# Will this change to a Trainium2 kernel pass its check?

The kernel runs 4 model parts in a row (deberta, vae, musicgen, opt350) on the 8 cores of one Trainium2 chip. It is written with Tile and Bass and kept as a source tree under src/, which a build step joins into one file. The check builds it, runs it in the instruction-level simulator with the race detector on, and compares the outputs with a reference. The source before the change passes.

## The change

~~~diff
--- a/src/common/norms.py
+++ b/src/common/norms.py
@@ -45,29 +45,38 @@
         self.env, self.x, self.tiles, self.n, self.eps, self.c, self.w = env, x, tiles, n, eps, c, w
     def _spread(self, v):
         return v.unsqueeze(1).to_broadcast([128, self.tiles, self.n])
+    def cast(self):
+        self.env.nc.scalar.copy(out=self.w[:], in_=self.x[:])
     def center(self):
         env, nc, n = self.env, self.env.nc, self.n
-        nc.scalar.copy(out=self.w[:], in_=self.x[:])
-        ps = env.banks("a")[:, :n]
+        ps = env.banks("m")[:, :n]
         for k in range(self.tiles):
             nc.tensor.matmul(ps, lhsT=env.consts.ones[:], rhs=self.w[:, k, :], start=k == 0, stop=k == self.tiles - 1)
         mean = env.small((n,), F32, "cn_mean")
         nc.vector.tensor_scalar_mul(mean[:], ps, 1.0 / (128 * self.tiles))
         nc.vector.tensor_tensor(out=self.c[:], in0=self.x[:], in1=self._spread(mean[:]), op=ALU.subtract)
         nc.vector.tensor_mul(out=self.w[:], in0=self.c[:], in1=self.c[:])
-    def scale(self, gain, bias, out):
+    def _each(self, v):
+        return v.unsqueeze(2).to_broadcast([128, self.tiles, self.n])
+    def root(self, gain):
         env, nc, n = self.env, self.env.nc, self.n
-        each = lambda v: v.unsqueeze(2).to_broadcast([128, self.tiles, n])
-        ps = env.banks("a")[:n, 0:1]
+        ps = env.banks("m")[:n, 0:1]
         for k in range(self.tiles):
             nc.tensor.matmul(ps, lhsT=self.w[:, k, :], rhs=env.consts.ones[:, 0:1], start=k == 0, stop=k == self.tiles - 1)
-        v, diag = env.small((1,), F32, "cn_v")[:n], env.small((n,), F32, "cn_diag")[:n]
+        v, self.diag = env.small((1,), F32, "cn_v")[:n], env.small((n,), F32, "cn_diag")[:n]
         nc.vector.tensor_scalar(out=v, in0=ps, scalar1=1.0 / (128 * self.tiles), scalar2=self.eps, op0=ALU.mult, op1=ALU.add)
         rsqrt(env, v, 1)
-        nc.vector.tensor_mul(out=self.c[:], in0=self.c[:], in1=each(gain))
-        nc.vector.tensor_scalar_mul(diag, env.consts.identf[:n, :n], v)
-        ps = env.banks("a")[:, :n]
-        nc.tensor.matmul(ps, lhsT=env.consts.onesf[:n, :], rhs=diag, start=True, stop=True)
+        nc.vector.tensor_mul(out=self.c[:], in0=self.c[:], in1=self._each(gain))
+        nc.vector.tensor_scalar_mul(self.diag, env.consts.identf[:n, :n], v)
+    def scale(self, bias, out):
+        env, nc, n = self.env, self.env.nc, self.n
+        ps = env.banks("m")[:, :n]
+        nc.tensor.matmul(ps, lhsT=env.consts.onesf[:n, :], rhs=self.diag, start=True, stop=True)
         nc.vector.tensor_mul(out=self.c[:], in0=self.c[:], in1=self._spread(ps))
-        nc.vector.tensor_add(out=out, in0=self.c[:], in1=each(bias))
+        nc.vector.tensor_add(out=out, in0=self.c[:], in1=self._each(bias))
+    def run(self, gain, bias, out):
+        self.cast()
+        self.center()
+        self.root(gain)
+        self.scale(bias, out)
 
--- a/src/deberta/attention.py
+++ b/src/deberta/attention.py
@@ -102,9 +102,10 @@
             then()
         return store
     def store_b(ps):
-        src = forwards(ps[E:128, 0:512])
-        nc.vector.tensor_scalar_mul(send[E:128, 0:4, :], src, col(EVEN, E, 128))
-        nc.scalar.activation(out=send[E:128, 4:8, :], in_=src, func=ACT.Copy, scale=col(ODD, E, 128))
+        t = env.arena("d_qtmp")[:].rearrange("p (s t) -> p s t", s=4)[E:128]
+        nc.scalar.copy(out=t, in_=forwards(ps[E:128, 0:512]))
+        for half, mask in ((0, EVEN), (1, ODD)):
+            nc.gpsimd.tensor_scalar_mul(send[E:128, 4 * half : 4 * half + 4, :], t, col(mask, E, 128))
     def store_rest(ps):
         rows = lambda lo, hi, first, n: send_rest[lo:hi, first : first + n, :].rearrange("p s t -> p (s t)").rearrange("p (a b) -> p a b", b=128)
         nc.scalar.copy(out=rows(0, E, 0, 8), in_=forwards(ps[0:E, 0:256]))
--- a/src/deberta/mlp.py
+++ b/src/deberta/mlp.py
@@ -7,7 +7,7 @@
     def __init__(self, env, w, cols, vectors):
         self.env, self.w, self.cols, self.vectors = env, w, cols, vectors
         self.buf = lambda name: env.arena("dm_" + name)
-    def _product(self, terms, bias):
+    def _product(self, terms, bias, fill=lambda n: None):
         nc, one = self.env.nc, self.env.consts.row
         self.z, self.stats = [], RowStats(self.env, 128, 2)
         for h, at in enumerate(HALVES):
@@ -17,6 +17,8 @@
             for i, (lhs, rhs, col) in enumerate(mine):
                 out = ps[:, :384] if col is None else ps[:, col - at.start : col - at.start + 128]
                 nc.tensor.matmul(out, lhsT=lhs, rhs=rhs if col is not None else rhs[:, at], start=False, stop=i == len(mine) - 1)
+                if i % 6 == 5:
+                    fill(1)
             self.z.append(ps[:, :384])
             self.stats.add(h, ps[:, :384])
     def _normalize(self):
@@ -39,10 +41,10 @@
                     nc.tensor.matmul(ps[:, i * 128 : (i + 1) * 128], lhsT=self.w["up"][:, k, 128 * f : 128 * (f + 1)], rhs=self.x1t[:, k, :], start=k == 0, stop=k == KD - 1)
             for i, f in enumerate(range(f0, f0 + PER)):
                 nc.scalar.activation(out=self.hid[:, f, :], in_=ps[:, i * 128 : (i + 1) * 128], func=ACT.Gelu_apprx_tanh, bias=self.cols["b_up"][:, f : f + 1], scale=1.0)
-    def down(self):
+    def down(self, fill):
         terms = [(self.x1t[:, k, :], self.env.consts.ident[:], 128 * k) for k in range(KD)]
         terms += [(self.hid[:, k, :], self.w["down"][:, k, :], None) for k in range(KF)]
-        self._product(terms, 1)
+        self._product(terms, 1, fill)
         self._normalize()
     def result(self, out, ready):
         env, nc = self.env, self.env.nc
--- a/src/deberta/rest.py
+++ b/src/deberta/rest.py
@@ -13,14 +13,18 @@
         self.env.nc.vector.tensor_add(out=z[:], in0=ps[:, : KD * N].rearrange("p (k t) -> p k t", k=KD), in1=b)
     def _norm(self, z, which, out):
         norm = ColumnNorm(self.env, z, KD, N, EPS, self.buf("c"), self.buf("w"))
+        norm.cast()
+        yield ANY
         norm.center()
         yield ANY
-        norm.scale(self.cols[f"g_{which}"], self.cols[f"b_{which}"], out[:])
+        norm.root(self.cols[f"g_{which}"])
+        yield ANY
+        norm.scale(self.cols[f"b_{which}"], out[:])
     def _product(self, ps, j, terms):
         for i, (lhs, rhs) in enumerate(terms):
             self.env.nc.tensor.matmul(ps[:, N * j : N * (j + 1)], lhsT=lhs, rhs=rhs, start=i == 0, stop=i == len(terms) - 1)
     def attention_output(self, mix, x):
-        w, ident, ps = self.w["wo"], self.env.consts.ident, self.env.banks("r")
+        w, ident, ps = self.w["wo"], self.env.consts.ident, self.env.banks("m")
         for j in range(KD):
             if j % 2 == 0:
                 yield PE
--- a/src/opt350/layer.py
+++ b/src/opt350/layer.py
@@ -31,8 +31,7 @@
         nc.vector.tensor_add(out=z[:], in0=ps, in1=x[:])
         nc.vector.tensor_add(out=z[:], in0=z[:], in1=spread(self.v[bias], KD))
         n = ColumnNorm(self.env, z, KD, B, EPS, self.buf("c"), self.buf("w"))
-        n.center()
-        n.scale(self.v[f"g_{norm}"], self.v[f"b_{norm}"], out[:])
+        n.run(self.v[f"g_{norm}"], self.v[f"b_{norm}"], out[:])
     def attention(self, y2):
         env, nc = self.env, self.env.nc
         self.xt, got = self.buf("xT"), self.buf("all")
--- a/src/schedule.py
+++ b/src/schedule.py
@@ -57,8 +57,9 @@
     d.main.up()
     rest = Filler(env.tc)
     rest.add(d.rest.attention_output(d.mix_rest, d.own_rest))
+    d.main.down(rest.step)
     rest.drain()
-    d.main.down()
+    v.w.turn()
     v.share_first(d.main.t, d.cols["g_m"], d.cols["b_m"])
     rest.add(d.rest.mlp())
     d.main.result(v.xh[:, :, HALO : HALO + OWN], KC)
--- a/src/vae/layer.py
+++ b/src/vae/layer.py
@@ -15,7 +15,6 @@
     def prepare(self):
         env = self.env
         self.groups = Groups(env)
-        self.w.turn()
         self.edges, self.got = env.arena("v_edges"), env.arena("v_got1")
         env.nc.gpsimd.memset(self.edges[0:4, :], 0.0)
         self.x = Exchange(env, [self.got[:8], self.edges[0:4, :]], sems=2)
~~~

## Review

The diff moves v.w.turn() out of prepare in src/vae/layer.py and puts d.main.down(rest.step) before rest.drain() in src/schedule.py. What does the schedule do around that hunk?

~~~text
$ cat -n src/schedule.py | sed -n '1,80p'
1	from concourse.bass import MemoryType
2	from src.common.arena import Arena, Banks
3	from src.common.consts import Consts, buffers
4	from src.common.stream import Stream
5	from src.common.weave import Filler
6	from src.deberta import layer as deberta
7	from src.deberta.config import MAIN0, T
8	from src.deberta.plan import BUFFERS as DEBERTA
9	from src.musicgen import layer as musicgen
10	from src.musicgen.plan import BUFFERS as MUSICGEN
11	from src.opt350 import layer as opt350
12	from src.opt350.plan import BUFFERS as OPT350
13	from src.stages import STAGES
14	from src.vae import layer as vae
15	from src.vae.config import HALO, KC, OWN
16	from src.vae.plan import BUFFERS as VAE
17	SMALL_SLOTS = 4
18	ARENA_BYTES = 188 * 1024
19	ROLES = {
20	    "t": (0, 1, 2),
21	    "o": (2, 1, 1),
22	    "sb": (3, 1, 1),
23	    "sa": (4, 2, 2),
24	    "a": (2, 1, 2),
25	    "g": (2, 1, 1),
26	    "r": (3, 1, 1),
27	    "m": (4, 1, 4),
28	    "w": (4, 1, 4),
29	}
30	def run_all(env):
31	    tc = env.tc
32	    with (
33	        tc.tile_pool(name="small", bufs=SMALL_SLOTS) as small,
34	        tc.tile_pool(name="arena", bufs=1) as arena,
35	        tc.tile_pool(name="banks", bufs=1, space=MemoryType.PSUM) as banks,
36	        tc.manual_schedule(),
37	    ):
38	        env.small_pool = small
39	        env.arena = Arena(env, arena, [*buffers(STAGES[0], STAGES[-1]), *DEBERTA, *VAE, *MUSICGEN, *OPT350], STAGES, ARENA_BYTES)
40	        env.banks = Banks(banks, ROLES)
41	        stages(env)
42	def stages(env):
43	    d, v, m, o = deberta.Layer(env), vae.Layer(env), musicgen.Layer(env), opt350.Layer(env)
44	    env.stream = Stream(env)
45	    d.load_first()
46	    env.consts = Consts(env)
47	    env.consts.warm(env, 8)
48	    hold = env.stream.hold
49	    d.project()
50	    d.attend()
51	    hold(d.mix_main[:])
52	    v.w.convs()
53	    v.w.projections()
54	    m.weights.outputs()
55	    d.main.attention_output(d.mix_main, d.own_main)
56	    v.prepare()
57	    d.main.up()
58	    rest = Filler(env.tc)
59	    rest.add(d.rest.attention_output(d.mix_rest, d.own_rest))
60	    rest.drain()
61	    d.main.down()
62	    v.share_first(d.main.t, d.cols["g_m"], d.cols["b_m"])
63	    rest.add(d.rest.mlp())
64	    d.main.result(v.xh[:, :, HALO : HALO + OWN], KC)
65	    rest.step(2)
66	    hold(v.got[:8])
67	    m.weights.source()
68	    v.first(rest.step)
69	    rest.step(2)
70	    hold(v.got[:8])
71	    m.weights.projections()
72	    v.second(rest.step)
73	    rest.add(v.w.turn_keys(), first=True)
74	    rest.step(5)
75	    hold(v.all[:])
76	    m.weights.mlp()
77	    o.weights.early()
78	    y0_main = d.collect(d.main)
79	    v.attention(rest.step)
80	    m.take(v.odd_rows)
~~~

The schedule puts the filler's drain at line 60 before d.main.down() at 61, v.prepare() at 56, and banks come from ROLES, where "m" is (4, 1, 4). Filler.step itself is not shown there. How does Banks, imported at line 2, turn a ROLES triple into banks and slots?

~~~text
$ cat -n src/common/arena.py | sed -n '1,80p'
1	from concourse import mybir
2	from src.common.env import F32
3	ALIGN = 32
4	class Buf:
5	    def __init__(self, name, cols, dtype, first, last, bufs=1):
6	        self.name, self.cols, self.dtype, self.bufs = name, tuple(cols), dtype, bufs
7	        self.first, self.last = first, last
8	        n = mybir.dt.size(dtype)
9	        for c in self.cols:
10	            n *= c
11	        self.slot = -(-n // ALIGN) * ALIGN
12	        self.size = self.slot * bufs
13	def place(bufs, stages, limit):
14	    at = {s: i for i, s in enumerate(stages)}
15	    span = {b.name: (at[b.first], at[b.last]) for b in bufs}
16	    assert len(span) == len(bufs), "two buffers share a name"
17	    order = sorted(bufs, key=lambda b: (-(b.size * (1 + span[b.name][1] - span[b.name][0])), -b.size, b.name))
18	    placed, offsets = [], {}
19	    for b in order:
20	        lo, hi = span[b.name]
21	        busy = sorted((o, o + n) for o, n, l, h in placed if l <= hi and lo <= h)
22	        offset = 0
23	        for a, z in busy:
24	            if a - offset >= b.size:
25	                break
26	            offset = max(offset, z)
27	        assert offset + b.size <= limit, f"no room for {b.name}: {b.size} bytes from {offset}, limit {limit}"
28	        placed.append((offset, b.size, lo, hi))
29	        offsets[b.name] = offset
30	    return offsets
31	def peaks(bufs, stages):
32	    at = {s: i for i, s in enumerate(stages)}
33	    return {s: sum(b.size for b in bufs if at[b.first] <= i <= at[b.last]) for i, s in enumerate(stages)}
34	class Arena:
35	    def __init__(self, env, pool, bufs, stages, limit):
36	        self.pool, self.env = pool, env
37	        self.bufs = {b.name: b for b in bufs}
38	        self.offsets = place(bufs, stages, limit)
39	        self.top = max(self.offsets[b.name] + b.size for b in bufs)
40	    def __call__(self, name):
41	        b = self.bufs[name]
42	        return self.pool.tile([128, *b.cols], b.dtype, name=name, offset=self.offsets[name], bufs=b.bufs)
43	class Banks:
44	    BANK = 2048
45	    def __init__(self, pool, roles):
46	        self.pool, self.roles = pool, roles
47	    def __call__(self, role, dtype=F32, cols=None):
48	        first, width, slots = self.roles[role]
49	        cols = cols or width * self.BANK // mybir.dt.size(dtype)
50	        return self.pool.tile([128, cols], dtype, name=f"ps_{role}", tag=f"ps_{role}", offset=first * self.BANK, bufs=slots)
~~~

Lines 5 and 58 of src/schedule.py name Filler from src/common/weave.py, whose step is now handed to d.main.down as fill. What does step(n) do, and does it respect the ANY and PE tags of the yields in src/deberta/rest.py?

~~~text
$ cat -n src/common/weave.py | sed -n '1,60p'
1	PE, ANY = "pe", "any"
2	class Filler:
3	    def __init__(self, tc):
4	        self.tc, self.queue, self.kind = tc, [], None
5	    def add(self, pieces, first=False):
6	        self.queue.insert(0 if first else len(self.queue), [pieces, next(pieces)])
7	    def step(self, n=1, kind=ANY):
8	        self.tc.no_sync_barrier()
9	        while n > 0 and self.queue and (kind == ANY or self.queue[0][1] == PE):
10	            n -= 1
11	            self.queue[0][1] = next(self.queue[0][0], None)
12	            if self.queue[0][1] is None:
13	                self.queue.pop(0)
14	        self.tc.no_sync_barrier()
15	    def drain(self):
16	        self.step(1 << 30)
~~~

Banks places each role at first times 2048 with the given number of slots, so by ROLES "m" rotates over banks 4 to 7 and "a" over 2 and 3. Filler.step ignores tags when kind is ANY, places a no_sync_barrier on each side and advances up to n pieces. In src/deberta/mlp.py, from the diff, which bank does _product hold while fill runs, and how many fills occur?

~~~text
$ cat -n src/deberta/mlp.py | sed -n '1,62p'
1	from src.common.env import ACT, BF
2	from src.common.norms import RowStats, gained_transpose, normalize_halves
3	from src.deberta.config import D, EPS, KD, KF
4	HALVES = (slice(0, 384), slice(384, 768))
5	PER = 4
6	class Main:
7	    def __init__(self, env, w, cols, vectors):
8	        self.env, self.w, self.cols, self.vectors = env, w, cols, vectors
9	        self.buf = lambda name: env.arena("dm_" + name)
10	    def _product(self, terms, bias):
11	        nc, one = self.env.nc, self.env.consts.row
12	        self.z, self.stats = [], RowStats(self.env, 128, 2)
13	        for h, at in enumerate(HALVES):
14	            ps = self.env.banks("a")
15	            nc.tensor.matmul(ps[:, :384], lhsT=one[0:1, :], rhs=self.vectors[0:1, bias, at], start=True, stop=False)
16	            mine = [t for t in terms if t[2] is None or at.start <= t[2] < at.stop]
17	            for i, (lhs, rhs, col) in enumerate(mine):
18	                out = ps[:, :384] if col is None else ps[:, col - at.start : col - at.start + 128]
19	                nc.tensor.matmul(out, lhsT=lhs, rhs=rhs if col is not None else rhs[:, at], start=False, stop=i == len(mine) - 1)
20	            self.z.append(ps[:, :384])
21	            self.stats.add(h, ps[:, :384])
22	    def _normalize(self):
23	        mean, rs = self.stats.finish(EPS)
24	        self.t = self.buf("t")
25	        normalize_halves(self.env, self.z, mean, rs, [self.t[:, at] for at in HALVES])
26	    def attention_output(self, mix, x):
27	        terms = [(self.env.consts.ident[:], x[:], None), *((mix[:, r, :], self.w["wo"][:, r, :], None) for r in range(8))]
28	        self._product(terms, 0)
29	        self._normalize()
30	        self.x1t = self.buf("x1T")
31	        gained_transpose(self.env, self.t, 128, KD, self.cols["g_a"], self.cols["b_a"], self.x1t)
32	    def up(self):
33	        nc = self.env.nc
34	        self.hid = self.buf("hid")
35	        for f0 in range(0, KF, PER):
36	            ps = self.env.banks("m")
37	            for i, f in enumerate(range(f0, f0 + PER)):
38	                for k in range(KD):
39	                    nc.tensor.matmul(ps[:, i * 128 : (i + 1) * 128], lhsT=self.w["up"][:, k, 128 * f : 128 * (f + 1)], rhs=self.x1t[:, k, :], start=k == 0, stop=k == KD - 1)
40	            for i, f in enumerate(range(f0, f0 + PER)):
41	                nc.scalar.activation(out=self.hid[:, f, :], in_=ps[:, i * 128 : (i + 1) * 128], func=ACT.Gelu_apprx_tanh, bias=self.cols["b_up"][:, f : f + 1], scale=1.0)
42	    def down(self):
43	        terms = [(self.x1t[:, k, :], self.env.consts.ident[:], 128 * k) for k in range(KD)]
44	        terms += [(self.hid[:, k, :], self.w["down"][:, k, :], None) for k in range(KF)]
45	        self._product(terms, 1)
46	        self._normalize()
47	    def result(self, out, ready):
48	        env, nc = self.env, self.env.nc
49	        gained_transpose(env, self.t[:, 128 * ready :], 128, KD - ready, self.cols["g_m"][:, ready:], self.cols["b_m"][:, ready:], out[:, ready:])
50	        ps = env.banks("t", BF, D)
51	        for k in range(KD):
52	            nc.tensor.transpose(ps[:, 128 * k : 128 * (k + 1)], out[:, k, :], env.consts.ident[:])
53	        self.y = self.buf("y")
54	        nc.scalar.copy(out=self.y[:], in_=ps[:])
~~~

_product holds one "a" bank, 2 or 3 by ROLES, per half and, after the change, calls fill at every sixth term of a half while that accumulation is open; the lines do not print KF and KD. Hazards so far: filler tiles that share banks or small slots with the open half, v.w.turn() moved later, and d_qtmp reuse. In src/deberta/rest.py, from the diff, which tiles and banks do the filler pieces take?

~~~text
$ cat -n src/deberta/rest.py | sed -n '1,62p'
1	from src.common.env import ACT, ALU, BF
2	from src.common.norms import ColumnNorm
3	from src.common.weave import ANY, PE
4	from src.deberta.config import D, EPS, KD, KF, OWN_REST
5	N = OWN_REST
6	def at(j):
7	    return slice(128 * j, 128 * (j + 1))
8	class Rest:
9	    def __init__(self, env, w, cols):
10	        self.env, self.w, self.cols, self.buf = env, w, cols, lambda n: env.arena(f"dr_{n}")
11	    def _evacuate(self, ps, z, bias):
12	        b = self.cols[bias].unsqueeze(2).to_broadcast([128, KD, N])
13	        self.env.nc.vector.tensor_add(out=z[:], in0=ps[:, : KD * N].rearrange("p (k t) -> p k t", k=KD), in1=b)
14	    def _norm(self, z, which, out):
15	        norm = ColumnNorm(self.env, z, KD, N, EPS, self.buf("c"), self.buf("w"))
16	        norm.center()
17	        yield ANY
18	        norm.scale(self.cols[f"g_{which}"], self.cols[f"b_{which}"], out[:])
19	    def _product(self, ps, j, terms):
20	        for i, (lhs, rhs) in enumerate(terms):
21	            self.env.nc.tensor.matmul(ps[:, N * j : N * (j + 1)], lhsT=lhs, rhs=rhs, start=i == 0, stop=i == len(terms) - 1)
22	    def attention_output(self, mix, x):
23	        w, ident, ps = self.w["wo"], self.env.consts.ident, self.env.banks("r")
24	        for j in range(KD):
25	            if j % 2 == 0:
26	                yield PE
27	            self._product(ps, j, [(x[:N, at(j)], ident[:N, :N]), *((w[:, r, at(j)], mix[:, r, :]) for r in range(8))])
28	        yield ANY
29	        z, self.x1 = self.buf("z"), self.buf("x1T")
30	        self._evacuate(ps, z, "b_o")
31	        yield from self._norm(z, "a", self.x1)
32	    def mlp(self):
33	        env, nc, x1, hid = self.env, self.env.nc, self.x1, self.buf("hid")
34	        for f0 in range(0, KF, 4):
35	            yield PE
36	            ps = env.banks("m")
37	            for i in range(4):
38	                for k in range(KD):
39	                    nc.tensor.matmul(ps[:, N * i : N * (i + 1)], lhsT=self.w["up"][:, k, at(f0 + i)], rhs=x1[:, k, :], start=k == 0, stop=k == KD - 1)
40	            for i in range(4):
41	                f = f0 + i
42	                nc.scalar.activation(out=hid[:, f, :], in_=ps[:, N * i : N * (i + 1)], func=ACT.Gelu_apprx_tanh, bias=self.cols["b_up"][:, f : f + 1], scale=1.0)
43	        ps = env.banks("r")
44	        for j in range(KD):
45	            yield PE
46	            self._product(ps, j, [(env.consts.ident[:], x1[:, j, :]), *((self.w["down"][:, k, at(j)], hid[:, k, :]) for k in range(KF))])
47	        yield ANY
48	        z, yt = self.buf("z"), self.buf("yT")
49	        self._evacuate(ps, z, "b_down")
50	        yield from self._norm(z, "m", yt)
51	        yield ANY
52	        ps = env.banks("t", BF, D)
53	        for k in range(KD):
54	            nc.tensor.transpose(ps[:N, at(k)], yt[:, k, :], env.consts.ident[:])
55	        self.y = self.buf("y")
56	        nc.vector.tensor_copy(out=self.y[:N, :], in_=ps[:N, :])
~~~

Rest.attention_output takes its bank before the first yield and uses w["wo"], mix and x at three PE pieces, then dr_z, dr_x1T, dr_c and dr_w. These accesses now lie inside down(), so wo, mix_rest and own_rest live longer. In src/deberta/plan.py, imported by src/schedule.py line 8, which stages bound those buffers and d_qtmp?

~~~text
$ cat -n src/deberta/plan.py | sed -n '1,75p'
1	from src.common.arena import Buf
2	from src.common.env import BF, F32
3	from src.deberta.config import D, KD, KF, OWN_MAIN, OWN_REST, RT, T
4	from src.deberta.inputs import WA, WB, WR
5	BUFFERS = [
6	    Buf("d_x", (2, D), BF, "d_in", "d_in", 6),
7	    Buf("d_xT", (KD, T), BF, "d_in", "d_att"),
8	    *(Buf(f"d_w{n}", (KD, 192), BF, "d_in", "d_in") for n in "kv"),
9	    Buf("d_wq", (KD, 192), BF, "d_in", "d_att"),
10	    Buf("d_vec1", (128,), BF, "d_in", "d_in"),
11	    Buf("d_vec1T", (2,), F32, "d_in", "d_in"),
12	    Buf("d_bv", (128,), BF, "d_in", "d_in"),
13	    Buf("d_qtmp", (512,), F32, "d_in", "d_att"),
14	    Buf("d_neg", (1,), F32, "d_in", "d_att"),
15	    Buf("d_pick", (2,), F32, "d_in", "d_att"),
16	    Buf("d_kT", (T,), BF, "d_in", "d_att"),
17	    Buf("d_qa", (T,), BF, "d_in", "d_att"),
18	    Buf("d_qb", (640,), BF, "d_in", "d_att"),
19	    Buf("d_v", (RT, 2, 65), BF, "d_in", "d_att"),
20	    *(Buf(f"d_bias_{n}", (w,), BF, "d_in", "d_att") for n, w in (("a", WA), ("b", WB), ("r", WR))),
21	    Buf("d_s", (T,), F32, "d_att", "d_att", 2),
22	    Buf("d_p", (T,), BF, "d_att", "d_att", 2),
23	    Buf("d_pT", (T,), BF, "d_att", "d_att", 2),
24	    Buf("d_mixn", (4, 64), BF, "d_att", "d_att", 2),
25	    Buf("d_send", (8, OWN_MAIN), BF, "d_att", "d_att"),
26	    Buf("d_send_rest", (8, OWN_REST), BF, "d_att", "d_att"),
27	    Buf("d_mix", (8, OWN_MAIN), BF, "d_att", "d_mlp"),
28	    Buf("d_mix_rest", (8, OWN_REST), BF, "d_att", "d_mlp"),
29	    Buf("d_own", (D,), BF, "d_in", "d_mlp"),
30	    Buf("d_own_rest", (D,), BF, "d_in", "d_mlp"),
31	    Buf("d_wo", (8, D), BF, "d_in", "d_mlp"),
32	    Buf("d_up", (KD, KF * 128), BF, "d_in", "v2"),
33	    Buf("d_down", (KF, D), BF, "d_in", "v3"),
34	    Buf("d_vec2", (128,), BF, "d_in", "d_att"),
35	    Buf("d_vec2T", (60,), F32, "d_att", "v3"),
36	    Buf("d_rows", (2, D), BF, "d_in", "d_mlp"),
37	    Buf("dm_t", (D,), BF, "d_mlp", "v1"),
38	    Buf("dm_x1T", (KD, OWN_MAIN), BF, "d_mlp", "d_mlp"),
39	    Buf("dm_hid", (KF, OWN_MAIN), BF, "d_mlp", "d_mlp"),
40	    Buf("dm_y", (D,), BF, "v1", "v3"),
41	    *(Buf(f"dr_{n}", (KD, OWN_REST), t, "d_mlp", "v3") for n, t in (("z", F32), ("c", F32), ("w", BF), ("x1T", BF), ("yT", BF))),
42	    Buf("dr_hid", (KF, OWN_REST), BF, "v1", "v3"),
43	    Buf("dr_y", (D,), BF, "v2", "m1"),
44	]
~~~

src/deberta/plan.py keeps wo, mix_rest, own_rest, dm_x1T and dm_hid to d_mlp, d_qtmp to d_att, and dr_z, dr_c, dr_w, dr_x1T and dr_yT from d_mlp to v3. The moved v.w.turn() comes from the diff's hunk on src/vae/layer.py. Where are turn, the users of the banks roles m, w, sa, a, o and g, and the env.small helper written in src?

~~~text
$ grep -rnE 'def (turn|small|turn_keys|share_first)\b|banks\("(m|w|sa|a|o|g)"|\.turn\(|d_qtmp|^STAGES' src
src/opt350/layer.py:16:        self.v.turn()
src/opt350/layer.py:25:        ps = self.env.banks("a")
src/opt350/attention.py:33:    ps = env.banks("m")
src/opt350/attention.py:40:    s = env.banks("a")
src/opt350/attention.py:52:    tp = env.banks("a")
src/opt350/attention.py:56:    o = env.banks("m")
src/opt350/attention.py:61:    pl = env.banks("a")
src/stages.py:1:STAGES = ("d_in", "d_att", "d_mlp", "v1", "v2", "v3", "m1", "m2", "m3", "o1", "o2")
src/deberta/layer.py:40:        self.heads.turn()
src/deberta/mlp.py:14:            ps = self.env.banks("a")
src/deberta/mlp.py:36:            ps = self.env.banks("m")
src/deberta/project.py:11:    ps = env.banks("m")
src/deberta/project.py:28:        self.a, self.b, self.t = env.arena("d_qa"), env.arena("d_qb"), env.arena("d_qtmp")
src/deberta/project.py:62:        ps = self.env.banks("m")
src/deberta/plan.py:13:    Buf("d_qtmp", (512,), F32, "d_in", "d_att"),
src/deberta/rest.py:36:            ps = env.banks("m")
src/deberta/attention.py:32:    def turn(self, u, lo, hi, ps=None):
src/deberta/attention.py:39:            self.acc = self.env.banks("o")
src/deberta/attention.py:74:                early = self.turn(now, 0, SPLIT, bank)
src/deberta/attention.py:90:                now.late = self.turn(now, SPLIT, RT)
src/musicgen/layer.py:24:        self.weights.cols.turn()
src/musicgen/layer.py:52:        banks = [env.banks("a") for _ in HALVES]
src/musicgen/layer.py:90:            ps = env.banks("m")
src/vae/layer.py:18:        self.w.turn()
src/vae/layer.py:27:    def share_first(self, t, gain, bias):
src/vae/groups.py:25:        ps = env.banks("g")
src/vae/groups.py:38:        ps = env.banks("g")
src/vae/conv.py:3:    banks = [env.banks("m") for _ in range(KC)]
src/vae/attention.py:38:        ps = env.banks("m")
src/vae/attention.py:50:    nc, ident, pt, o = env.nc, env.consts.ident, env.arena("v_pT"), env.banks("g")
src/vae/weights.py:21:    def turn_keys(self):
src/vae/weights.py:30:    def turn(self):
src/vae/weights.py:31:        self.cols.turn()
src/common/products.py:10:    ps = ps if ps is not None else env.banks("m")[:, :n]
src/common/products.py:15:    ps = ps if ps is not None else env.banks("m")[:n, : cols.stop - cols.start]
src/common/products.py:20:    ps = env.banks("m")[:, :cols]
src/common/stream.py:40:    def turn(self):
src/common/consts.py:45:        ps = env.banks("w")
src/common/env.py:18:    def small(self, cols, dtype, name):
src/common/heads.py:12:        lo, ps = slice(E * h, E * (h + 1)), env.banks("m")
(44 lines in all)
~~~

The grep showed turn in src/vae/weights.py:30 calling self.cols.turn(), defined at src/common/stream.py:40, and src/vae/conv.py:3 taking KC "m" banks at once, while the diff's norm now takes "m" too. In src/vae/layer.py, from the diff, what do prepare, share_first, first and second need from the turned columns, and where does fill run?

~~~text
$ cat -n src/vae/layer.py | sed -n '1,80p'
1	from src.common.consts import LEFT_OK, RIGHT_OK
2	from src.common.env import ACT, ALU, BF, F32
3	from src.common.exchange import Collect, Exchange
4	from src.common.norms import gained_transpose
5	from src.common.weave import PE
6	from src.vae.attention import attend, queries, transposed_product, turn_rows, weights
7	from src.vae.config import C, HALO, KC, OWN
8	from src.vae.conv import convolve
9	from src.vae.groups import Groups, Silu
10	from src.vae.weights import Weights
11	class Layer:
12	    def __init__(self, env):
13	        self.env = env
14	        self.w = Weights(env)
15	    def prepare(self):
16	        env = self.env
17	        self.groups = Groups(env)
18	        self.w.turn()
19	        self.edges, self.got = env.arena("v_edges"), env.arena("v_got1")
20	        env.nc.gpsimd.memset(self.edges[0:4, :], 0.0)
21	        self.x = Exchange(env, [self.got[:8], self.edges[0:4, :]], sems=2)
22	        self.ends = (env.consts.col(LEFT_OK), env.consts.col(RIGHT_OK))
23	    def _share(self, x, n, slot=0):
24	        out = self.env.arena(f"v_out{n}")
25	        self.groups.moments(x, out)
26	        self.x.gather(self.got[:8], out[:8, :], slot)
27	    def share_first(self, t, gain, bias):
28	        env = self.env
29	        self.gain, self.bias = gain, bias
30	        self.xh = env.arena("v_xh")
31	        self.own = self.xh[:, 0:KC, HALO : HALO + OWN]
32	        self.x.neighbours(self.edges[0:4, :], t[0:2, 0:C], t[OWN - 2 : OWN, 0:C], 1)
33	        gained_transpose(env, t, OWN, KC, gain, bias, self.own)
34	        self._share(self.own, 1)
35	        self.x.close()
36	    def _halo(self):
37	        env, nc = self.env, self.env.nc
38	        ps = env.banks("t", BF, 4 * KC)
39	        for k in range(KC):
40	            nc.tensor.transpose(ps[:, 4 * k : 4 * (k + 1)], self.edges[0:4, 128 * k : 128 * (k + 1)], env.consts.ident[:4, :4])
41	        m = env.small((KC, 4), F32, "halo")
42	        spread = lambda v, n: v[:, 0:KC].unsqueeze(2).to_broadcast([128, KC, n])
43	        nc.vector.tensor_mul(out=m[:], in0=ps[:].rearrange("p (k c) -> p k c", c=4), in1=spread(self.gain, 4))
44	        for src, at in ((0, 0), (2, OWN + HALO)):
45	            nc.vector.tensor_add(out=self.xh[:, 0:KC, at : at + 2], in0=m[:, :, src : src + 2], in1=spread(self.bias, 2))
46	    def first(self, fill):
47	        env, nc, half = self.env, self.env.nc, self.w.half
48	        self._halo()
49	        a, b = self.groups.scale_shift(self.got, half["g_r1"], half["b_r1"])
50	        fill(1, PE)
51	        self.got = env.arena("v_got2")
52	        self.x = Exchange(env, [self.got[:8]])
53	        self.y = env.arena("v_y1")
54	        silu = Silu(env, self.xh[:, 0:KC], a, b, env.arena("v_h1"), OWN + 4)
55	        env.consts.warm(env, 4)
56	        silu.start(2, self.ends)
57	        convolve(env, self.w.taps[0], silu, OWN + 2, lambda o, ps: nc.scalar.activation(out=self.y[:, o, :], in_=ps, func=ACT.Identity, bias=self.w.first[:, o : o + 1], scale=1.0))
58	        self._share(self.y[:, :, 1 : 1 + OWN], 2)
59	        self.x.close()
60	    def second(self, fill):
61	        env, nc, c, half = self.env, self.env.nc, self.w.cols, self.w.half
62	        a, b = self.groups.scale_shift(self.got, half["g_r2"], half["b_r2"])
63	        fill(1, PE)
64	        self.got, self.all = env.arena("v_got3"), env.arena("v_all")
65	        self.x = Exchange(env, [self.got[:8], self.all[:]], sems=3)
66	        self.x2, xb = env.arena("v_x2"), env.arena("v_x2b")
67	        silu = Silu(env, self.y, a, b, env.arena("v_h2"), OWN + 2)
68	        env.consts.warm(env, 4)
69	        silu.start(1, self.ends)
70	        nc.scalar.preload_act_table(ACT.Exp)
71	        def evacuate(o, ps):
72	            nc.vector.scalar_tensor_tensor(out=self.x2[:, o, :], in0=ps, scalar=c["b_c2c"][:, o : o + 1], in1=self.own[:, o, :], op0=ALU.add, op1=ALU.add)
73	            nc.scalar.copy(out=xb[:, o, :], in_=self.x2[:, o, :])
74	        convolve(env, self.w.taps[1], silu, OWN, evacuate)
75	        halves = [(self.all[:, i].rearrange("p r k t -> p r (k t)"), xb[:, 2 * i : 2 * i + 2, :].rearrange("p k t -> p (k t)")) for i in range(2)]
76	        self.x.gather(*halves[0], 1)
77	        self._share(self.x2, 3)
78	        self.x.gather(*halves[1], 2)
79	        self.x.close()
80	    def attention(self, fill):
~~~

share_first is the first method after the moved turn and reads no w.cols itself; first and second read w.half, w.first and w.cols, and fill runs at lines 50 and 63, before convolve. The diff adds two yields to each norm, and rest.mlp() takes the norm's "m" banks at a later step. In src/schedule.py, after line 80, is the filler drained before its result is collected, and what runs around those steps?

~~~text
$ cat -n src/schedule.py | sed -n '78,125p'
78	    y0_main = d.collect(d.main)
79	    v.attention(rest.step)
80	    m.take(v.odd_rows)
81	    rest.drain()
82	    v.all_rows()
83	    y0_main.store()
84	    m.source()
85	    hold(m.got[:])
86	    o.weights.output()
87	    m.self_attention(9)
88	    y0_rest = d.collect(d.rest)
89	    hold(m.all[:])
90	    o.weights.mlp()
91	    m.cross_attention(9)
92	    y0_rest.store()
93	    y1_all = v.collect()
94	    m.mlp_first()
95	    o.keys()
96	    y1_all.store()
97	    y2 = m.mlp_second()
98	    o.attention(y2)
99	    m.store()
100	    o.mlp()
~~~

rest.drain() at line 81 comes before d.collect(d.rest) at line 88, so the added yields leave no piece behind. That closes the piece count; the banks in that window stay open. Next is v.w.turn(), now after down(): src/vae/weights.py:30, found by the earlier grep. Which tiles does it read and write, and does anything between the old and new place need them?

~~~text
$ cat -n src/vae/weights.py | sed -n '1,60p'
1	from src.common.env import BF
2	from src.common.stream import Columns, rows_first
3	from src.common.weave import ANY
4	from src.vae.config import C, KC
5	VECTORS = ("g_r1", "b_r1", "b_c1c", "time", "g_r2", "b_r2", "b_c2c", "g_at", "b_at", "b_q", "b_v", "b_o")
6	class Weights:
7	    def __init__(self, env):
8	        self.env, self.ins = env, env.layer_inputs("vae_")
9	    def convs(self):
10	        env, ins = self.env, self.ins
11	        load = lambda c, j: rows_first(env, f"v_w_c{c}_{j}", ins[f"w_c{c}"][j])
12	        self.taps = [[load(1, j) for j in range(3)]]
13	        self.cols = Columns(env, "v_vec", 52)
14	        for n in VECTORS:
15	            self.cols.add(n, ins[n][0] if n == "time" else ins[n])
16	        self.cols.load()
17	        self.taps.append([load(2, j) for j in range(3)])
18	    def projections(self):
19	        env, ins = self.env, self.ins
20	        self.w = {n: rows_first(env, f"v_w_{n}", ins[f"w_{n}"]) for n in "kqvo"}
21	    def turn_keys(self):
22	        env, t = self.env, self.env.arena("v_w_kT")
23	        for e in range(KC):
24	            yield ANY
25	            ps = env.banks("t", BF, C)
26	            for k in range(KC):
27	                env.nc.tensor.transpose(ps[:, 128 * k : 128 * (k + 1)], self.w["k"][:, k, 128 * e : 128 * (e + 1)], env.consts.ident[:])
28	            env.nc.vector.tensor_copy(out=t[:, e, :], in_=ps[:])
29	        self.w["kT"] = t
30	    def turn(self):
31	        self.cols.turn()
32	        t, self.half = self.env.arena("v_half"), {}
33	        for i, n in enumerate(("g_r1", "b_r1", "g_r2", "b_r2")):
34	            self.half[n] = t[:, KC * i : KC * (i + 1)]
35	            self.env.nc.vector.tensor_scalar_mul(self.half[n], self.cols[n], 0.5)
36	        self.first = self.env.arena("v_first")
37	        self.env.nc.vector.tensor_add(out=self.first[:], in0=self.cols["b_c1c"], in1=self.cols["time"])
~~~

turn() calls self.cols.turn() on the columns loaded by convs(), a body not yet read, and then writes v_half and v_first; share_first and down, as read, name neither, so the new place precedes the reads in first and second. Still open: the small-pool slots held over fill, the d_qtmp reuse, and the banks in v.attention. Which lines allocate small tiles, call fill, or use the query tile self.t and store_b?

~~~text
$ grep -rnE 'small\(.*"(cn|rs|mv|st|ln|row|mean|rt|hl)|small_pool|fill\(|self\.t\[|store_b|store_rest|Buf\("v_(vec|half|first)|\bstats = |bn_stats|self\.small|small\(\(' src
src/opt350/attention.py:21:    odd = env.small((1,), F32, "o_odd")[:BH]
src/opt350/attention.py:43:    low = env.small((1,), F32, "o_low")[:BH]
src/opt350/attention.py:46:    total = env.small((1,), F32, "o_total")[:BH]
src/opt350/attention.py:48:    inv = env.small((1,), F32, "o_inv")[:BH]
src/deberta/mlp.py:12:        self.z, self.stats = [], RowStats(self.env, 128, 2)
src/deberta/mlp.py:25:        normalize_halves(self.env, self.z, mean, rs, [self.t[:, at] for at in HALVES])
src/deberta/mlp.py:49:        gained_transpose(env, self.t[:, 128 * ready :], 128, KD - ready, self.cols["g_m"][:, ready:], self.cols["b_m"][:, ready:], out[:, ready:])
src/deberta/project.py:23:        self.env.nc.scalar.activation(out=self.t[:, lo : lo + n], in_=ps[:, :n], func=ACT.Identity, bias=self.bias, scale=1.0)
src/deberta/project.py:38:        t = self.t[E:128, : ps.shape[1]].rearrange("p (a b) -> p a b", b=128)
src/deberta/attention.py:23:            m = env.small((1,), F32, "row_min")
src/deberta/attention.py:46:        inv = env.small((4,), F32, "row_inv")
src/deberta/attention.py:104:    def store_b(ps):
src/deberta/attention.py:108:    def store_rest(ps):
src/deberta/attention.py:116:    return [(a[0:4], store_a(0)), (b, store_b), (a[4:8], store_a(4, sent)), ([*rest, Unit(1, q.b[:, 512:640], tr[:, 0:T])], store_rest)]
src/musicgen/layer.py:56:        y, stats = self.buf(name), RowStats(env, T, 2)
src/musicgen/layer.py:67:        stats = RowStats(env, T, 1)
src/vae/layer.py:41:        m = env.small((KC, 4), F32, "halo")
src/vae/layer.py:50:        fill(1, PE)
src/vae/layer.py:63:        fill(1, PE)
src/vae/layer.py:94:        fill(2, PE)
src/vae/groups.py:16:        st, mv = env.small((KC, 6), F32, "gn_st"), env.arena("v_moments")
src/vae/groups.py:19:            nc.vector.bn_stats(out=st[:, k, :], in_=x[:, k, :])
src/vae/groups.py:22:        sq = env.small((KC, 1), F32, "gn_sq")
src/vae/groups.py:30:        total = env.small((KC, 2), F32, "gn_total")[:8]
src/vae/groups.py:33:        t = env.small((KC,), F32, "gn_t")[:8]
src/vae/groups.py:41:        a, b = env.small((KC,), F32, "gn_a"), env.small((KC,), F32, "gn_b")
src/vae/plan.py:5:    Buf("v_vec", (128,), BF, "d_att", "d_mlp"),
src/vae/plan.py:6:    Buf("v_vecT", (52,), F32, "d_mlp", "v3"),
src/vae/plan.py:11:    Buf("v_half", (4 * KC,), F32, "d_mlp", "v3"),
src/vae/plan.py:12:    Buf("v_first", (KC,), F32, "d_mlp", "v3"),
src/vae/attention.py:14:    neg = env.small((KC,), F32, "v_nega")
src/vae/attention.py:35:    low = env.small((2,), F32, "v_low")
src/vae/attention.py:43:    lowest = env.small((1,), F32, "v_lowest")
src/vae/attention.py:45:    p, total = env.arena("v_p"), env.small((2,), F32, "v_total")
src/vae/attention.py:58:    inv = env.small((1,), F32, "v_inv")
src/schedule.py:38:        env.small_pool = small
src/common/stream.py:45:        env.nc.vector.tensor_copy(out=self.t[:, :n], in_=ps[:, :n])
src/common/stream.py:48:        return self.t[:, lo : lo + n]
src/common/env.py:15:        self.arena = self.banks = self.consts = self.small_pool = None
src/common/env.py:19:        return self.small_pool.tile([128, *cols], dtype, name=name)
(49 lines in all)
~~~

Small tiles are tagged by their own names, v_vec lives to d_mlp, and project.py:38 uses the query tile self.t; the full lifetime of v_edges and v_got1, now allocated before turn() reads v_vec, was not shown. In what order do store_b's writes to send and its sending stand?

~~~text
$ grep -rnE 'Buf\(f?"v_(edges|got|out|w_|xh)|\*\(Buf\(f"v_|banks\("t"|\bsent\b|send\[|store\(|forwards|d\.attend|attend\(|queries\(|def drain|self\.t = |fill\b.*:$|hold\(self' src
src/opt350/layer.py:40:        ps = env.banks("t", BF, D)
src/opt350/layer.py:46:        mt = attend(env, self.tables, qt, kn, vn, self.kt, self.weights.vp)
src/opt350/layer.py:63:        ps = env.banks("t", BF, D)
src/opt350/attention.py:8:        ps = env.banks("t", BF, 8 * S)
src/opt350/attention.py:26:def attend(env, tables, qt, kn, vn, kt, vp):
src/deberta/layer.py:64:    def attend(self):
src/deberta/layer.py:71:        def sent():
src/deberta/layer.py:72:            x.scatter(self.mix_main[:], send[:].rearrange("p s t -> p (s t)"), 0)
src/deberta/layer.py:73:        att.run(batches(env, self.q, self.tables, send, send_rest, sent), {6: self.q.rest, 9: self.cols.turn})
src/deberta/mlp.py:24:        self.t = self.buf("t")
src/deberta/mlp.py:50:        ps = env.banks("t", BF, D)
src/deberta/project.py:6:    ps = env.banks("t", BF, D)
src/deberta/project.py:20:        self.t = env.arena("d_kT")
src/deberta/project.py:28:        self.a, self.b, self.t = env.arena("d_qa"), env.arena("d_qb"), env.arena("d_qtmp")
src/deberta/rest.py:52:        ps = env.banks("t", BF, D)
src/deberta/attention.py:33:        ps = ps if ps is not None else self.env.banks("t", BF)
src/deberta/attention.py:72:                bank = env.banks("t", BF)
src/deberta/attention.py:94:def forwards(x):
src/deberta/attention.py:96:def batches(env, q, tables, send, send_rest, sent):
src/deberta/attention.py:100:        def store(ps):
src/deberta/attention.py:101:            nc.scalar.copy(out=send[0:E, first : first + 4, :], in_=forwards(ps[0:E, 0:512]))
src/deberta/attention.py:105:        src = forwards(ps[E:128, 0:512])
src/deberta/attention.py:106:        nc.vector.tensor_scalar_mul(send[E:128, 0:4, :], src, col(EVEN, E, 128))
src/deberta/attention.py:107:        nc.scalar.activation(out=send[E:128, 4:8, :], in_=src, func=ACT.Copy, scale=col(ODD, E, 128))
src/deberta/attention.py:110:        nc.scalar.copy(out=rows(0, E, 0, 8), in_=forwards(ps[0:E, 0:256]))
src/deberta/attention.py:112:            nc.vector.tensor_scalar_mul(rows(E, 128, 4 * half, 4), forwards(ps[E:128, 256:384]), col(mask, E, 128))
src/deberta/attention.py:116:    return [(a[0:4], store_a(0)), (b, store_b), (a[4:8], store_a(4, sent)), ([*rest, Unit(1, q.b[:, 512:640], tr[:, 0:T])], store_rest)]
src/musicgen/layer.py:109:    def store(self):
src/vae/layer.py:38:        ps = env.banks("t", BF, 4 * KC)
src/vae/layer.py:46:    def first(self, fill):
src/vae/layer.py:60:    def second(self, fill):
src/vae/layer.py:80:    def attention(self, fill):
src/vae/layer.py:91:        q = queries(env, self.w, h, a)
src/vae/layer.py:95:        mt = attend(env, self.w, p, total, rows, a, b)
src/vae/layer.py:100:        ps = env.banks("t", BF, C)
src/vae/layer.py:106:        ps = env.banks("t", BF, C)
src/vae/plan.py:7:    *(Buf(f"v_w_c1_{j}", (KC, C), BF, "d_att", "v1") for j in range(3)),
src/vae/plan.py:8:    *(Buf(f"v_w_c2_{j}", (KC, C), BF, "d_att", "v2") for j in range(3)),
src/vae/plan.py:9:    Buf("v_w_k", (KC, C), BF, "d_mlp", "v2"),
src/vae/plan.py:10:    *(Buf(f"v_w_{n}", (KC, C), BF, "d_mlp", "v3") for n in "qvo"),
(64 lines in all)
~~~

The last grep did not show the stages of v_edges and v_got1. It showed that store_b sits second in the batch list of deberta/attention.py:116, before store_a(4, sent), and that q.rest runs at 6 in deberta/layer.py:73. d_qtmp and v_got1 stay partly open. The question is whether the changed kernel passes the check.

## Verdict

1. The change runs Rest.attention_output inside the open accumulation of Main.down, moves four bank requests to "m", delays v.w.turn(), splits ColumnNorm and routes store_b through d_qtmp.
2. Banks: the open half holds "a" (banks 2 and 3). The old "r" (3) would have shared bank 3 and the old norm the "a" slots. Now every bank of the filler pieces inside down() is "m" (4 to 7), one for the product and three for the norm, against four slots; up() has finished before them. Closed.
3. Lifetimes: deberta/plan.py keeps wo, mix_rest, own_rest, dm_x1T and dm_hid to d_mlp, and dr_z, dr_c, dr_w and dr_x1T start there. Closed.
4. Pieces: schedule.py still drains before share_first and, at line 81, before collect(d.rest). Calls at vae/layer.py:50, 63 and 94 ask for PE pieces, so the norm cannot start there. Closed.
5. turn(): v_vec lives to d_mlp and the users of its results are first and later. v_edges and v_got1 are now allocated before it; their stages were not read, though prepare already ran before up(), so they likely start in d_mlp. Open, weighed small.
6. d_qtmp weighs most: a late q.rest could use the query tile after store_b takes it. Entry 6 likely precedes the end of batch b, and store_b precedes sent. Tile likely orders the two writes on gpsimd; its code was not read. Open, judged harmless, with the same values.

Forecast: passes.

## The check

~~~text
tile_stack_deberta_vae_musicgen_opt350.py: 37 modules, 1796 lines
Relative error of output 0 in the simulator: 3.900e-03
Relative error of output 1 in the simulator: 4.738e-03
Relative error of output 2 in the simulator: 5.710e-03
Relative error of output 3 in the simulator: 1.149e-02
1 passed
~~~

## What the pass rests on

The changed kernel passed, which does not show why. The candidate is the "m" bank of ColumnNorm.root, since the "a" role has two slots and both halves of Main.down are still to be read by _normalize. How does the config define KD and KF, which set the fill count and so decide whether root runs while both halves are held?

~~~text
$ grep -rnE 'K[DF]|^D\b|^F\b' src/deberta/config.py
2:KD, KF, RT = D // 128, FF // 128, T // 128
~~~

Which lines of src/common/norms.py ask for banks, and in which role?

~~~text
$ grep -rnE 'banks\(|def |self\.z|in0=z|in_=z' src/common/norms.py
2:def rsqrt(env, v, cols, out=None):
7:    def __init__(self, env, rows, parts):
10:    def add(self, i, x):
12:    def finish(self, eps):
19:def normalize(env, x, mean, rs, out):
21:def normalize_halves(env, halves, mean, rs, outs):
27:def gained_transpose(env, t, rows, tiles, gain, bias, out, times=1):
30:    parts = [(env.banks("t", BF, n * rows), lo, n) for lo, n in ((0, cut), (cut, tiles - cut))]
44:    def __init__(self, env, x, tiles, n, eps, c, w):
46:    def _spread(self, v):
48:    def cast(self):
50:    def center(self):
52:        ps = env.banks("m")[:, :n]
59:    def _each(self, v):
61:    def root(self, gain):
63:        ps = env.banks("m")[:n, 0:1]
71:    def scale(self, bias, out):
73:        ps = env.banks("m")[:, :n]
77:    def run(self, gain, bias, out):
~~~

src/common/norms.py asks for "m" once in root, at line 63, and config line 2 defines KD and KF from D and FF without their numbers; those two constants stay to be read. What values do D and FF have in src/deberta/config.py?

~~~text
$ grep -rnE 'D|FF|OWN_REST' src/deberta/config.py
1:T, D, E, FF = 1280, 768, 64, 3072
2:KD, KF, RT = D // 128, FF // 128, T // 128
6:OWN_MAIN, OWN_REST = 128, 32
~~~

D is 768 and FF is 3072, so KD is 6 and KF is 24. A half has 3 + 24 = 27 terms and four fills, after terms 6, 12, 18 and 24. Three product pieces, then evacuation with cast, come in the first half; center and root are the first two fills of the second. Does taking only the "m" role from root stop the kernel?

ColumnNorm.root takes its bank as "m" so that the norm needs no slot of "a" while Main._product holds both. Root is the sixth filler piece, so it runs in the second half of down(): the first half's bank is still to be read by _normalize, the second is still accumulating. With "a", which has two slots, root asks for a slot while both halves hold them; the first half's last read stands later in the program and follows matmuls placed behind root on the tensor engine. The build should find that cycle.

~~~diff
--- a/src/common/norms.py
+++ b/src/common/norms.py
@@ -60,7 +60,7 @@
         return v.unsqueeze(2).to_broadcast([128, self.tiles, self.n])
     def root(self, gain):
         env, nc, n = self.env, self.env.nc, self.n
-        ps = env.banks("m")[:n, 0:1]
+        ps = env.banks("a")[:n, 0:1]
         for k in range(self.tiles):
             nc.tensor.matmul(ps, lhsT=self.w[:, k, :], rhs=env.consts.ones[:, 0:1], start=k == 0, stop=k == self.tiles - 1)
         v, self.diag = env.small((1,), F32, "cn_v")[:n], env.small((n,), F32, "cn_diag")[:n]
~~~

Likely a deadlock at the build: Tile's scheduler should report a wait for a ps_a tile slot at the matmul in root, src/common/norms.py line 65, reached through fill in src/deberta/mlp.py; no core should run.

~~~text
tile_stack_deberta_vae_musicgen_opt350.py: 37 modules, 1796 lines
E   concourse.bass_interp.DeadlockException: Deadlock detected!
E   Tile ps_a_1566 (needed by I-1567, InstMatmult from src/common/norms.py:65) is waiting for a slot of tag 'ps_a' (without tag= or offset=, a tile's tag is its name) of pool 'banks' (bufs=2); all of that tag's slots are held by ps_a_1440, ps_a_1538.
E   If the tiles on a line above must be live at the same time, raise bufs= for their tag or give some of them another tag.
E   If tiles on the same bytes must be live at the same time, give one of them other bytes, for example with offset= or a larger ring window.
Core 0 deadlocked waiting for tile slot ps_a_1566 (space=PSUM, bytes=262144, tag=Some("ps_a_banks_101")) in I-1567
(cores stuck: [0]; every core's waits and its program are in check.log)
1 failed
~~~

## Why

In src/deberta/mlp.py, Main._product takes one "a" bank per half, and _normalize still reads both after the second half ends; src/schedule.py gives "a" two slots. The change runs the pieces of Rest.attention_output inside down(), so ColumnNorm.root falls in the second half; it takes "m", which has four slots. With that one request back on "a", Tile's scheduler stopped the build at src/common/norms.py:65: the new ps_a tile waited for a slot while ps_a_1440 and ps_a_1538 held both. The runs do not isolate the later v.w.turn(), the d_qtmp copy or the other three "m" choices. In these runs, the kernel held when no norm asked for an "a" bank between down()'s first bank request and its _normalize, and failed when root did.

Read before the verdict: src/schedule.py:1-80, src/common/arena.py:1-80, src/common/weave.py:1-60, src/deberta/mlp.py:1-62, src/deberta/rest.py:1-62, src/deberta/plan.py:1-75, src/vae/layer.py:1-80, src/schedule.py:78-125, src/vae/weights.py:1-60.
